# Will this change to a Trainium2 kernel pass its check?

The kernel runs 3 model parts in a row (eva02, sana, gemma270) on the 8 cores of one Trainium2 chip. It is written with Tile and Bass and kept as a source tree under src/, which a build step joins into one file. The check builds it, runs it in the instruction-level simulator with the race detector on, and compares the outputs with a reference. The source before the change passes.

## The change

~~~diff
--- a/src/common/consts.py
+++ b/src/common/consts.py
@@ -18,6 +18,7 @@
     for name, n, dtype in (("ones", 128, BF16), ("ones32", 128, FP32), ("zero", 8, FP32), ("minus_half", 16, FP32), ("spare", 8, FP32)):
         c[name] = shelf.put(name, [128, n], dtype)
     c["hot"] = shelf.put("hot", [128, 4, 128], BF16)
+    c["spare_row"] = c["hot"].rearrange("p a b -> p (a b)")
 def load(m, lane):
     table = m.nc.inline_tensor(np.concatenate([np.eye(128, dtype=np.float32), swap_matrix()], axis=1), name="eye_swap")
     m.preload("Exp")
@@ -78,8 +79,7 @@
             whole = source.shape[0] // 128
             batch.add(lane, self.raw[at : at + whole, :], source[0 : whole * 128].rearrange("(n p) -> n p", p=128))
             if whole < n:
-                rest = source[whole * 128 :]
-                batch.add(lane, self.raw[at + whole : at + n, 0 : rest.shape[0]], rest.unsqueeze(0))
+                batch.add(lane, self.raw[at + whole : at + n, :], source[-128 + source.shape[0] :].unsqueeze(0))
         self.loaded = batch.all
     def turn(self, bank):
         m = self.m
--- a/src/common/exchange.py
+++ b/src/common/exchange.py
@@ -53,6 +53,7 @@
             else:
                 g.sem_inc(here, ENGINES)
         self.sent[name] = (here, ENGINES, None)
+        m.named.append(whole)
         return there
     def await_at_first(self, there, whole):
         m, s = self.m, self.m.nc.sync
--- a/src/common/machine.py
+++ b/src/common/machine.py
@@ -59,10 +59,10 @@
         self.psum.free = [None] * 8
         before = {i.name for i in self.nc.all_instructions()}
         with self.tc.tile_critical(name=name, done=done):
-            self.also = {}
+            self.also, self.named = {}, []
             yield self
             body = [i for i in self.nc.all_instructions() if i.name not in before]
-            mine = [*self.sbuf.touched(body), self.psum.t[:]]
+            mine = [*self.sbuf.touched(body), self.psum.t[:], *self.named]
             for lane in self.lanes[:4]:
                 if lane.n:
                     done[(lane.sem, lane.n)] = mine
--- a/src/common/norm.py
+++ b/src/common/norm.py
@@ -1,7 +1,6 @@
 from concourse import mybir
 from src.common.arena import FP32
 OP = mybir.AluOpType
-ACT = mybir.ActivationFunctionType
 def rsqrt(m, out, var, eps, after):
     m.dve.wait(after)
     m.pool.wait(m.dve.mark(m.nc.vector.tensor_scalar(out, var, eps, None, OP.add)), m.const["ones_at"])
@@ -13,23 +12,16 @@
         self.stats = shelf.put(f"{name}_stats", [128, pieces, 6], FP32)
         self.mv = shelf.put(f"{name}_mv", [128, 2], FP32)
         self.rstd = shelf.put(f"{name}_rstd", [128, 1], FP32)
-        self.nmr = shelf.put(f"{name}_nmr", [128, 1], FP32)
     def piece(self, i, view, *after):
         self.m.dve.wait(*after)
         self.last = self.m.dve.mark(self.m.nc.vector.bn_stats(self.stats[:, i, :], view))
         return self.last
-    def close(self, eps, for_act=True):
+    def close(self, eps):
         m, v = self.m, self.m.nc.vector
         m.dve.wait(self.last)
-        flat = self.stats.rearrange("p a b -> p (a b)")
-        self.ready = rsqrt(m, self.rstd, self.mv[:, 1:2], eps, m.dve.mark(v.bn_aggr(self.mv, flat)))
-        m.dve.wait(self.ready)
-        if for_act:
-            self.ready_act = m.dve.mark(v.tensor_scalar(self.nmr, self.mv[:, 0:1], self.rstd, -1.0, OP.mult, OP.mult))
-    def rows_dve(self, out, in_):
+        self.joined = m.dve.mark(v.bn_aggr(self.mv, self.stats.rearrange("p a b -> p (a b)")))
+        self.ready = rsqrt(m, self.rstd, self.mv[:, 1:2], eps, self.joined)
+    def rows(self, out, in_):
         self.m.dve.wait(self.ready)
         return self.m.dve.mark(self.m.nc.vector.tensor_scalar(out, in_, self.mv[:, 0:1], self.rstd, OP.subtract, OP.mult))
-    def rows_act(self, out, in_):
-        self.m.act.wait(self.ready_act)
-        return self.m.act.mark(self.m.nc.scalar.activation(out, in_, ACT.Identity, bias=self.nmr, scale=self.rstd))
 
--- a/src/common/stream.py
+++ b/src/common/stream.py
@@ -32,6 +32,11 @@
         load = self.by_name[name]
         self.m.pe.wait(load.ready)
         return self.view(load, part)
+    def use_all(self, name, n):
+        load = self.by_name[name]
+        self.m.pe.wait(load.ready)
+        tiles = sum(shape[1] for _, shape, _ in load.parts)
+        return self.slots[load.slot][:, 0 : tiles * n].rearrange("p (k n) -> p k n", n=n)
     def done(self, name, mark):
         self.by_name[name].freed = mark
     def hold(self, name, *marks):
--- a/src/common/turn.py
+++ b/src/common/turn.py
@@ -12,8 +12,8 @@
 def out_scaled(m, lane, bank, pieces, after):
     lane.wait(after)
     marks = []
-    for at, dst, scale, bias in pieces:
-        src = m.psum.half_words(bank)[0 : dst.shape[0], at : at + dst.shape[1]]
+    for at, dst, scale, bias, *rows in pieces:
+        src = m.psum.half_words(bank)[rows[0] if rows else slice(0, 128), at : at + dst.shape[1]]
         if lane is m.act:
             inst = m.nc.scalar.activation(dst, src, ACT.Identity, bias=bias, scale=scale)
         else:
@@ -27,17 +27,14 @@
     mark = lane.mark(inst)
     m.bank_free(mark, bank)
     return mark
-def own_tokens(m, z, z_marks, out, tiles, banks, scale, bias):
-    marks = [None] * tiles
-    for base in range(0, tiles, 8):
-        for half, lane in ((0, m.act), (1, m.dve)):
-            mine = [k for k in range(base + half, min(base + 8, tiles), 2)]
-            if not mine:
-                continue
-            bank = banks[(base // 8 * 2 + half) % len(banks)]
-            done = blocks(m, bank, [z[:, k * 128 : (k + 1) * 128] for k in mine], [z_marks(k) for k in mine])
-            pieces = [(i * 128, out[:, k, :], scale(k), bias(k)) for i, k in enumerate(mine)]
-            for k, mark in zip(mine, out_scaled(m, lane, bank, pieces, done)):
-                marks[k] = mark
-    return marks
+def normalized(m, moments, x, z, out, pieces, scale, bias, again=()):
+    marks = {}
+    for ks, bank, lane in pieces:
+        cols = slice(ks[0] * 128, ks[-1] * 128 + 128)
+        done = moments.rows(z[:, cols], x[:, cols])
+        turned = blocks(m, bank, [z[:, k * 128 : (k + 1) * 128] for k in ks], [done])
+        places = [(i, k) for i, k in enumerate(ks)] + [(ks.index(b), k) for b, k in again if b in ks]
+        got = out_scaled(m, lane, bank, [(i * 128, out[:, k, :], scale(k), bias(k)) for i, k in places], turned)
+        marks |= {k: mark for (_, k), mark in zip(places, got)}
+    return [marks[k] for k in sorted(marks)]
 
--- /dev/null
+++ b/src/common/warm.py
@@ -0,0 +1,7 @@
+def keep(m, bank, count, *after):
+    m.pe.wait(*after)
+    m.bank_wait(bank)
+    for _ in range(count):
+        inst = m.nc.tensor.matmul(m.psum.bank(bank), m.const["eye"], m.const["spare_row"], start=True, stop=True)
+    m.bank_free(m.pe.mark(inst), bank)
+
--- a/src/eva02/attend.py
+++ b/src/eva02/attend.py
@@ -60,17 +60,17 @@
         peaks.find(m, L, 0, tile, 2 * (tile % 3))
         if tile == 4:
             peaks.to_row(m, L, 0, 0, 6)
-    peaks.find(m, L, 1, 0, 4)
+    peaks.find(m, L, 1, 0, 4, False)
     peaks.to_row(m, L, 0, 1, 7)
     after_rows()
     scores(m, L, 0)
     scores(m, L, 1)
-    peaks.find(m, L, 1, 1, 6)
+    peaks.find(m, L, 1, 1, 6, False)
     for step in range(16):
         values(m, L, step)
         if step < 6:
             scores(m, L, step + 2)
-            peaks.find(m, L, 1, step + 2, 6)
+            peaks.find(m, L, 1, step + 2, 6, False)
         elif step == 6:
             peaks.to_row(m, L, 1, 0, 6)
             peaks.to_row(m, L, 1, 1, 7)
--- a/src/eva02/config.py
+++ b/src/eva02/config.py
@@ -6,6 +6,6 @@
 CHUNK = 448
 HID_CHUNKS = HID // CHUNK
 HID_KT = -(-HID // 128)
-LAST = HID - 128 * (HID_KT - 1)
+OLD = 128 * HID_KT - HID
 SCORE_SCALE = 0.125
 
--- a/src/eva02/ffn.py
+++ b/src/eva02/ffn.py
@@ -33,21 +33,17 @@
     m.dve.wait(last)
     L.half_at = getattr(L, "half_at", []) + [m.dve.mark(m.nc.vector.bn_aggr(L.half[:, g, :], L.stats[g].rearrange("p a b -> p (a b)")))]
     L.peer_half_at = getattr(L, "peer_half_at", []) + [m.exchange.to_peer(f"half{g}", L.half_peer[1 - g], L.half[:, g, :], [L.half_at[g]])]
-def down(m, L, rows, g, base, between=lambda i: None):
-    marks = [None, None]
-    for i in range(4):
-        last = i == 3
-        ks = (9, 10) if last else range(3 * i, 3 * i + 3)
-        parts = [m.stream.use(f"e_down{i}", p) for p in range(2 if last else 1)]
-        rhs = (lambda k, cols: parts[k - 9][:, cols]) if last else (lambda k, cols: parts[0][:, k - 3 * i, cols])
-        lhs = lambda k: L.zhT[0 : (C.LAST if k == 10 else 128), g, k, :]
-        for half in range(2):
-            cols = slice(half * 512, half * 512 + 512)
-            bias = rows.row("eva02_b_down", half * 512, half * 512 + 512) if last and g == 0 else None
-            marks[half] = dense.group(m, base + half, 512, lhs, lambda k: rhs(k, cols), ks, bias, lambda k: L.zhT_at[g][k], i == 0, last)
-        if g == 0:
-            m.stream.done(f"e_down{i}", marks[1])
-        between(i)
+def down(m, L, rows, g, base, between=lambda half: None):
+    marks = []
+    views = [m.stream.use_all(f"e_down{i}", C.D) for i in range(4)]
+    for half in range(2):
+        cols = slice(half * 512, half * 512 + 512)
+        bias = rows.row("eva02_b_down", half * 512, half * 512 + 512) if g == 0 else None
+        rhs = lambda k: views[k // 3][:, k % 3, cols]
+        marks.append(dense.group(m, base + half, 512, lambda k: L.zhT[:, g, k, :], rhs, range(C.HID_KT), bias, lambda k: L.zhT_at[g][k]))
+        between(half)
+    for i in range(4 if g == 0 else 0):
+        m.stream.done(f"e_down{i}", marks[1])
     return marks
 def send_part(m, L, marks, base):
     sent = []
--- a/src/eva02/hidden.py
+++ b/src/eva02/hidden.py
@@ -24,14 +24,14 @@
         L.zh_at[g].append(m.dve.mark(inst))
 def turned(m, L, g, cols, banks, lanes):
     L.zhT_at[g] = [None] * C.HID_KT
+    spans = [(k * 128, k * 128 + 128) for k in range(C.HID_KT - 1)] + [(C.HID - 128, C.HID)]
     for i, (bank, lane) in enumerate(zip(banks, lanes)):
         ks = range(4 * i, min(4 * i + 4, C.HID_KT))
-        blocks = [L.zh[:, g, k * 128 : min((k + 1) * 128, C.HID)] for k in ks]
-        done = turn.blocks(m, bank, blocks, [L.zh_at[g][min((ks[-1] * 128 + 127) // C.CHUNK, C.HID_CHUNKS - 1)]])
+        done = turn.blocks(m, bank, [L.zh[:, g, a:b] for a, b in spans[ks[0] : ks[-1] + 1]], [L.zh_at[g][(spans[ks[-1]][1] - 1) // C.CHUNK]])
         pieces = []
         for j, k in enumerate(ks):
-            n = blocks[j].shape[1]
-            pieces.append((j * 128, L.zhT[0:n, g, k, :], cols.col("eva02_g_hid", k)[0:n, :], cols.col("eva02_b_hid", k)[0:n, :]))
+            rows = slice(C.OLD if k == C.HID_KT - 1 else 0, 128)
+            pieces.append((j * 128, L.zhT[rows, g, k, :], cols.col("eva02_g_hid", k)[rows, :], cols.col("eva02_b_hid", k)[rows, :], rows))
         for k, mark in zip(ks, turn.out_scaled(m, lane, bank, pieces, done)):
             L.zhT_at[g][k] = mark
 
--- a/src/eva02/layer.py
+++ b/src/eva02/layer.py
@@ -1,3 +1,5 @@
+from src.common import warm
+from src.eva02 import config as C
 from src.eva02 import attend, ffn, hidden, norm_in, project, qkv, rope, tokens
 def fill(m, L):
     g, pool = m.nc.gpsimd, m.pool
@@ -8,6 +10,9 @@
             pool.wait(pool.mark(g.memset(L.arm[n][other, h, :], value)))
     L.arm_filled = pool.so_far
     L.va_ones = pool.mark(g.memset(L.va, 1.0))
+def clear_old(m, L):
+    for g in range(2):
+        m.dve.mark(m.nc.vector.memset(L.zhT[0 : C.OLD, g, C.HID_KT - 1, :], 0.0))
 def begin(m, L):
     L.rstd_at, L.z_at, L.turned, L.hT_at = {}, {}, {}, {0: [], 1: []}
     L.raw_at, L.products_at, L.turn_free, L.turns, L.arm_at, L.row_at, L.peak_at, L.mix_at = {}, {}, [None, None], 0, {}, {}, {}, {}
@@ -44,15 +49,17 @@
     rope.combine(m, L, "q", 1)
     qkv.keep_v(m, L, 1)
 def rest(m, L, cols, rows, with_half):
+    clear_old(m, L)
     marks = project.project(m, L, rows)
     project.residual(m, L, marks)
     project.turn_own(m, L, cols)
     ffn.gate_up(m, L, rows)
     L.zh_at, L.zhT_at = {}, {}
     hidden.normalize(m, L, 1)
+    warm.keep(m, 3, 8, L.half_at[1])
     hidden.turned(m, L, 1, cols, (4, 5, 6), (m.act, m.dve, m.act))
     hidden.normalize(m, L, 0)
-    own_turned = lambda i: i == 1 and hidden.turned(m, L, 0, cols, (7, 4, 5), (m.act, m.dve, m.act))
+    own_turned = lambda half: half == 0 and hidden.turned(m, L, 0, cols, (7, 4, 5), (m.act, m.dve, m.act))
     marks = ffn.down(m, L, rows, 1, 0, own_turned)
     ffn.send_part(m, L, marks, 0)
     m.stream.hold("s_o0", L.part_at)
--- a/src/eva02/peaks.py
+++ b/src/eva02/peaks.py
@@ -1,22 +1,26 @@
 from concourse import mybir
 OP = mybir.AluOpType
 ROW = (64, 0)
-def find(m, L, h, tile, pair):
-    q, k = L.arm["q"], L.arm["k"]
+def find(m, L, h, tile, pair, whole=True):
+    q, k, v = L.arm["q"], L.arm["k"], m.nc.vector
+    done = []
     for half in range(2):
         m.pe.wait(L.arm_at["q", tile // 4], L.arm_at["k", half])
         m.bank_wait(pair + half)
         rhs = k[:, h, half * 512 : half * 512 + 512]
-        inst = m.nc.tensor.matmul(m.psum.bank(pair + half), q[:, h, tile * 128 : (tile + 1) * 128], rhs, start=True, stop=True)
-    m.dve.wait(m.pe.mark(inst))
-    both = m.psum.banks(pair, 2).rearrange("p a b -> p (a b)")
-    mark = L.peak_at[h, tile] = m.dve.mark(m.nc.vector.tensor_reduce(L.peak[:, h, tile : tile + 1], both, mybir.AxisListType.X, OP.max))
-    m.bank_free(mark, pair, pair + 1)
+        done.append(m.pe.mark(m.nc.tensor.matmul(m.psum.bank(pair + half), q[:, h, tile * 128 : (tile + 1) * 128], rhs, start=True, stop=True)))
+    for half in range(1 if whole else 2):
+        m.dve.wait(done[1] if whole else done[half])
+        src = m.psum.banks(pair, 2).rearrange("p a b -> p (a b)") if whole else m.psum.bank(pair + half)
+        mark = m.dve.mark(v.tensor_reduce(L.peak[:, h, tile, half : half + 1], src, mybir.AxisListType.X, OP.max))
+        m.bank_free(mark, *((pair, pair + 1) if whole else (pair + half,)))
+    L.peak_at[h, tile] = mark
 def to_row(m, L, h, half, bank):
     tiles = range(half * 4, half * 4 + 4)
     four = slice(half * 4, half * 4 + 4)
-    m.pool.wait(L.peak_at[h, tiles[-1]])
-    m.pe.wait(m.pool.mark(m.nc.gpsimd.tensor_copy(L.peak16[:, h, four], L.peak[:, h, four])))
+    m.dve.wait(L.peak_at[h, tiles[-1]])
+    first, second = L.peak[:, h, four, 0], L.peak[:, h, four, h]
+    m.pe.wait(m.dve.mark(m.nc.vector.tensor_tensor(L.peak16[:, h, four], first, second, OP.max)))
     m.bank_wait(bank)
     row = slice(ROW[h], ROW[h] + 1)
     for i, t in enumerate(tiles):
--- a/src/eva02/plan.py
+++ b/src/eva02/plan.py
@@ -15,7 +15,7 @@
         self.arm = {"q": w.put("qa", [128, 2, C.TOKENS], BF16), "k": w.put("ka", [128, 2, C.TOKENS], BF16)}
         self.va = w.put("va", [128, 8, 2, 66], BF16)
         self.p = w.put("p", [128, 3, C.TOKENS], BF16)
-        self.peak = w.put("peak", [128, 2, 8], FP32)
+        self.peak = w.put("peak", [128, 2, 8, 2], FP32)
         self.peak16 = w.put("peak16", [128, 2, 8], BF16)
         self.over = w.put("over", [128, 2, 8], FP32)
         self.mix = w.put("mix", [128, 8, 128], BF16)
@@ -55,7 +55,7 @@
             out.append(Load(f"e_{n}{c}", [(0, [128, C.KT, C.CHUNK], ktiles(w[n], c * C.CHUNK, (c + 1) * C.CHUNK))]))
     for i in range(3):
         out.append(Load(f"e_down{i}", [(0, [128, 3, C.D], ktiles(w["down"][i * 384 : (i + 1) * 384, :], 0, C.D))]))
-    tail = [(0, [128, C.D], w["down"][1152:1280, :]), (C.D, [C.LAST, C.D], w["down"][1280:1344, :])]
+    tail = [(0, [128, 1, C.D], ktiles(w["down"][1152:1280, :], 0, C.D)), (C.D, [128, 1, C.D], ktiles(w["down"][C.HID - 128 :, :], 0, C.D))]
     out.append(Load("e_down3", tail))
     return out
 
--- a/src/eva02/project.py
+++ b/src/eva02/project.py
@@ -1,21 +1,18 @@
 from concourse import mybir
-from src.common import dense, turn
+from src.common import dense, turn, warm
 from src.common.norm import Moments
 from src.eva02 import config as C
 OP = mybir.AluOpType
 def trade(m, L):
     L.recv_at = m.exchange.spread("mix", L.recv, L.mixT, L.mixT_at, rearrange="R p (S t) -> S p R t")
 def project(m, L, rows):
-    marks = [None, None]
+    marks = []
+    views = [m.stream.use(f"e_o{i}") for i in range(3)]
+    for half in range(2):
+        cols = slice(half * 512, half * 512 + 512)
+        bias = rows.row("eva02_b_o", half * 512, half * 512 + 512)
+        marks.append(dense.group(m, half, 512, lambda k: L.recv[:, k, :], lambda k: views[k // 3][:, k % 3, cols], range(8), bias, lambda k: L.recv_at))
     for i in range(3):
-        w = m.stream.use(f"e_o{i}")
-        ks = range(i * 3, min(i * 3 + 3, 8))
-        for half in range(2):
-            cols = slice(half * 512, half * 512 + 512)
-            bias = rows.row("eva02_b_o", half * 512, half * 512 + 512) if i == 2 else None
-            marks[half] = dense.group(
-                m, half, 512, lambda k: L.recv[:, k, :], lambda k: w[:, k - i * 3, cols], ks, bias, lambda k: L.recv_at, i == 0, i == 2
-            )
         m.stream.done(f"e_o{i}", marks[1])
     return marks
 def residual(m, L, marks):
@@ -27,14 +24,14 @@
         done = m.dve.mark(m.nc.vector.tensor_tensor(L.x1[:, cols], m.psum.bank(half), L.own[:, cols], OP.add))
         m.bank_free(done, half)
         L.mo.piece(half, L.x1[:, cols], done)
+        warm.keep(m, 7, 4, marks[half], done)
     L.mo.close(C.EPS)
-    L.z_own = [L.mo.rows_dve(L.z[:, 0:512], L.x1[:, 0:512]), L.mo.rows_act(L.z[:, 512:1024], L.x1[:, 512:1024])]
+    warm.keep(m, 7, 4, L.mo.joined)
 def turn_own(m, L, cols):
     m.act.wait(cols.ready)
     m.dve.wait(cols.ready)
-    own = turn.own_tokens(
-        m, L.z, lambda k: L.z_own[k // 4], L.zT[0], C.KT, (2, 3), lambda k: cols.col("eva02_g_m", k), lambda k: cols.col("eva02_b_m", k)
-    )
-    peer = m.exchange.to_peer("zT", L.zT[1], L.zT[0], own[-2:])
+    pieces = [((0, 1, 2, 3), 2, m.act), ((4, 5, 6, 7), 3, m.dve)]
+    own = turn.normalized(m, L.mo, L.x1, L.z, L.zT[0], pieces, lambda k: cols.col("eva02_g_m", k), lambda k: cols.col("eva02_b_m", k))
+    peer = m.exchange.to_peer("zT", L.zT[1], L.zT[0], [own[3], own[7]])
     L.zT_at = [own, [peer] * C.KT]
 
--- a/src/gemma270/layer.py
+++ b/src/gemma270/layer.py
@@ -1,9 +1,8 @@
 from src.gemma270 import attend, ffn, project, qkv
-def attention(m, L, y1_at, meanwhile):
+def attention(m, L, y1_at):
     qkv.tokens(m, L, y1_at)
     qkv.project(m, L)
     qkv.heads(m, L)
-    meanwhile()
     attend.scores(m, L)
     attend.softmax(m, L)
     attend.values(m, L)
--- a/src/sana/config.py
+++ b/src/sana/config.py
@@ -5,7 +5,7 @@
 CHUNKS = D // CHUNK
 UP = [(a, min(a + CHUNK, HID)) for a in range(0, HID, CHUNK)]
 HID_KT = -(-HID // 128)
-LAST = HID - 128 * (HID_KT - 1)
+OLD = 128 * HID_KT - HID
 WITH_SUM = HEAD + 1
 GROUPS = HEADS // 4
 STATE = GROUPS * WITH_SUM
--- a/src/sana/ffn.py
+++ b/src/sana/ffn.py
@@ -3,38 +3,40 @@
 from src.sana import config as C
 OP = mybir.AluOpType
 ACT = mybir.ActivationFunctionType
+def clear_old(m, L):
+    for g in range(2):
+        m.dve.mark(m.nc.vector.memset(L.hidT[0 : C.OLD, g, C.HID_KT - 1, :], 0.0))
 def up(m, L, cols):
     L.hidT_at = [[None] * C.HID_KT for _ in range(2)]
     for g, tokens in enumerate((L.hT, L.hT_peer)):
         for c, (a, b) in enumerate(C.UP):
             w = m.stream.use(f"s_up{c}")
             bank = (4 * g + c) % 4
-            tiles = [slice(x, min(x + 128, b - a)) for x in range(0, b - a, 128)]
+            tiles = [slice(x, x + 128) for x in range(0, b - a - 127, 128)]
+            if tiles[-1].stop < b - a:
+                tiles.append(slice(b - a - 128, b - a))
             ready = lambda k: L.h2T_at[k] if g == 0 else L.peer_at
             done = dense.turned(m, bank, lambda k, t: w[:, k, t], lambda k: tokens[:, k, :], tiles, range(C.KT), ready)
             if g == 1:
                 m.stream.done(f"s_up{c}", done)
             m.act.wait(done, cols.ready)
-            for i, t in enumerate(tiles):
-                k, n = a // 128 + i, t.stop - t.start
-                src = m.psum.bank(bank)[0:n, i * 128 : (i + 1) * 128]
-                bias = cols.col("sana_b_mup", k)[0:n, :]
-                L.hidT_at[g][k] = m.act.mark(m.nc.scalar.activation(L.hidT[0:n, g, k, :], src, ACT.Gelu_apprx_tanh, bias=bias, scale=1.0))
+            for i in range(len(tiles)):
+                k = a // 128 + i
+                rows = slice(C.OLD if k == C.HID_KT - 1 else 0, 128)
+                src = m.psum.bank(bank)[rows, i * 128 : (i + 1) * 128]
+                bias = cols.col("sana_b_mup", k)[rows, :]
+                L.hidT_at[g][k] = m.act.mark(m.nc.scalar.activation(L.hidT[rows, g, k, :], src, ACT.Gelu_apprx_tanh, bias=bias, scale=1.0))
             m.bank_free(L.hidT_at[g][k], bank)
 def down(m, L, rows, g, base):
-    marks = [None] * 3
-    for i in range(4):
-        last = i == 3
-        parts = [m.stream.use(f"s_down{i}", p) for p in range(2 if last else 1)]
-        ks = (9, 10, 11) if last else range(3 * i, 3 * i + 3)
-        lhs = lambda k: L.hidT[0 : (C.LAST if k == 11 else 128), g, k, :]
-        for c in range(3):
-            cols = slice(c * C.CHUNK, (c + 1) * C.CHUNK)
-            bias = rows.row("sana_b_mdown", c * C.CHUNK, (c + 1) * C.CHUNK) if last and g == 0 else None
-            rhs = lambda k: parts[1][:, cols] if k == 11 else parts[0][:, k - 3 * i, cols]
-            marks[c] = dense.group(m, base + c, C.CHUNK, lhs, rhs, ks, bias, lambda k: L.hidT_at[g][k], i == 0, last)
-        if g == 0:
-            m.stream.done(f"s_down{i}", marks[2])
+    views = [m.stream.use_all(f"s_down{i}", C.D) for i in range(4)]
+    marks = []
+    for c in range(3):
+        cols = slice(c * C.CHUNK, (c + 1) * C.CHUNK)
+        bias = rows.row("sana_b_mdown", c * C.CHUNK, (c + 1) * C.CHUNK) if g == 0 else None
+        rhs = lambda k: views[k // 3][:, k % 3, cols]
+        marks.append(dense.group(m, base + c, C.CHUNK, lambda k: L.hidT[:, g, k, :], rhs, range(C.HID_KT), bias, lambda k: L.hidT_at[g][k]))
+    for i in range(4 if g == 0 else 0):
+        m.stream.done(f"s_down{i}", marks[2])
     return marks
 def send_part(m, L, marks, base):
     sent = []
--- a/src/sana/layer.py
+++ b/src/sana/layer.py
@@ -1,7 +1,9 @@
+from src.common import warm
 from src.sana import config as C, ffn, mix, norm_in, project, qkv
-def run(m, L, cols, rows, after_norm, meanwhile):
+def run(m, L, cols, rows, meanwhile):
     L.m1.close(C.EPS)
-    after_norm()
+    warm.keep(m, 7, 4)
+    warm.keep(m, 7, 4, L.m1.joined)
     norm_in.turned(m, L, cols)
     m.dve.mark(m.nc.vector.memset(L.part, 0.0))
     qkv.keys(m, L, rows)
@@ -12,6 +14,7 @@
     mix.total(m, L, got)
     meanwhile()
     mix.shares(m, L)
+    ffn.clear_old(m, L)
     project.project(m, L, rows)
     project.turned(m, L, cols)
     ffn.up(m, L, cols)
--- a/src/sana/norm_in.py
+++ b/src/sana/norm_in.py
@@ -7,18 +7,10 @@
         L.m1.piece(2, L.y0[:, 0:128], after)
     L.m1.piece(half, L.y0[:, half * 512 : half * 512 + 512], after)
 def turned(m, L, cols):
-    z_at = [L.m1.rows_dve(L.z[:, 0:512], L.y0[:, 0:512]), L.m1.rows_act(L.z[:, 512:1024], L.y0[:, 512:1024])]
-    L.hT_at = [None] * C.KT
-    g = lambda k: cols.col("sana_g_a", k)
-    b = lambda k: cols.col("sana_b_a", k)
-    for half, lane in ((0, m.act), (1, m.dve)):
-        mine = list(range(half, 8, 2))
-        lane.wait(cols.ready)
-        done = turn.blocks(m, 4 + half, [L.z[:, k * 128 : (k + 1) * 128] for k in mine], z_at)
-        pieces = [(i * 128, L.hT[:, k, :], g(k), b(k)) for i, k in enumerate(mine)]
-        if half == 0:
-            mine.append(8)
-            pieces.append((0, L.hT[:, 8, :], g(8), b(8)))
-        for k, mark in zip(mine, turn.out_scaled(m, lane, 4 + half, pieces, done)):
-            L.hT_at[k] = mark
+    m.act.wait(cols.ready)
+    m.dve.wait(cols.ready)
+    pieces = [((0, 1, 2, 3), 4, m.act), ((4, 5, 6, 7), 5, m.dve)]
+    L.hT_at = turn.normalized(
+        m, L.m1, L.y0, L.z, L.hT, pieces, lambda k: cols.col("sana_g_a", k), lambda k: cols.col("sana_b_a", k), [(0, 8)]
+    )
 
--- a/src/sana/plan.py
+++ b/src/sana/plan.py
@@ -43,7 +43,7 @@
         out.append(Load(f"s_up{c}", [(0, [128, C.KT, b - a], ktiles(w["mup"], a, b))]))
     for i in range(3):
         out.append(Load(f"s_down{i}", [(0, [128, 3, C.D], ktiles(w["mdown"][i * 384 : (i + 1) * 384, :], 0, C.D))]))
-    tail = [(0, [128, 2, C.D], ktiles(w["mdown"][1152:1408, :], 0, C.D)), (2 * C.D, [C.LAST, C.D], w["mdown"][1408:1440, :])]
+    tail = [(0, [128, 2, C.D], ktiles(w["mdown"][1152:1408, :], 0, C.D)), (2 * C.D, [128, 1, C.D], ktiles(w["mdown"][C.HID - 128 :, :], 0, C.D))]
     out.append(Load("s_down3", tail))
     return out
 
--- a/src/sana/project.py
+++ b/src/sana/project.py
@@ -1,5 +1,5 @@
 from concourse import mybir
-from src.common import dense, turn
+from src.common import dense, turn, warm
 from src.common.norm import Moments
 from src.sana import config as C
 OP = mybir.AluOpType
@@ -17,13 +17,13 @@
                 mark = m.dve.mark(m.nc.vector.tensor_tensor(L.x1[:, lo:hi], m.psum.bank(c)[:, lo - a : hi - a], y, OP.add))
         m.bank_free(mark, c)
         L.m2.piece(c, L.x1[:, a:b], mark)
+    warm.keep(m, 7, 4, mark)
     L.m2.close(C.EPS)
+    warm.keep(m, 7, 4, L.m2.joined)
 def turned(m, L, cols):
-    z = [L.m2.rows_dve(L.z[:, 0:640], L.x1[:, 0:640]), L.m2.rows_act(L.z[:, 640:1152], L.x1[:, 640:1152])]
     m.act.wait(cols.ready)
     m.dve.wait(cols.ready)
-    own = L.h2T_at = turn.own_tokens(
-        m, L.z, lambda k: z[k // 5], L.hT, C.KT, (4, 5, 6, 7), lambda k: cols.col("sana_g_m", k), lambda k: cols.col("sana_b_m", k)
-    )
-    L.peer_at = m.exchange.to_peer("s_hT", L.hT_peer, L.hT, own[-2:])
+    pieces = [((0, 1, 2), 4, m.act), ((3, 4, 5), 5, m.dve), ((6, 7, 8), 6, m.act)]
+    L.h2T_at = turn.normalized(m, L.m2, L.x1, L.z, L.hT, pieces, lambda k: cols.col("sana_g_m", k), lambda k: cols.col("sana_b_m", k))
+    L.peer_at = m.exchange.to_peer("s_hT", L.hT_peer, L.hT, [L.h2T_at[5], L.h2T_at[8]])
 
--- a/src/schedule.py
+++ b/src/schedule.py
@@ -62,20 +62,21 @@
         eva02.rest(m, E, cols, rows, lambda half, mark: norm_in.moments(m, S, half, mark))
         load_cache(m, G, "v", [E.recv_at])
         m.stream.issue(upto="s_up0")
+        there = [m.exchange.to_first("y0", y0_all, E.y, E.y_at)]
     with m.section("sana"):
         m.preload("Gelu_apprx_tanh")
-        there = []
         def while_state_travels():
             gemma_tables.build(m, G, gcols)
             for i in range(len(cache.GROUPS)):
                 cache.turn_keys(m, G, i, 3 + i % 4, (m.act, m.dve)[i % 2])
-        sana.run(m, S, scols, rows, lambda: there.append(m.exchange.to_first("y0", y0_all, E.y, E.y_at)), while_state_travels)
+        sana.run(m, S, scols, rows, while_state_travels)
         m.stream.issue()
         m.exchange.await_at_first(there[0], y0_all)
     store(nc, outs[0], y0_all, E.y)
     with m.section("gemma270_attention"):
         m.preload("Exp")
-        gemma.attention(m, G, S.y_at, lambda: there.append(m.exchange.to_first("y1", y1_all, S.y, [S.y_at])))
+        there.append(m.exchange.to_first("y1", y1_all, S.y, [S.y_at]))
+        gemma.attention(m, G, S.y_at)
         m.exchange.await_at_first(there[1], y1_all)
     store(nc, outs[1], y1_all, S.y)
     with m.section("gemma270_rest"):
~~~

## Review

The diff adds ffn.clear_old, a vector memset of L.hidT rows 0 to C.OLD with no wait, placed between mix.shares and project.project in src/sana/layer.py. Where is hidT placed, and which lines of src/ put tiles on shelves that it could share bytes with?

~~~text
$ grep -rnE '\.put\(|hidT|zhT|Shelf\(|shelf\(|\.after\(|\.over\(' src
src/sana/plan.py:9:        w = Shelf(m.sbuf, "s", "work")
src/sana/plan.py:10:        self.z = w.put("z", [128, C.D], BF16)
src/sana/plan.py:11:        self.hT = w.put("hT", [128, C.KT, 128], BF16)
src/sana/plan.py:12:        self.x1 = w.put("x1", [128, C.D], FP32)
src/sana/plan.py:13:        self.mix = w.put("mix", [128, C.D], BF16)
src/sana/plan.py:14:        self.mixT = w.put("mixT", [128, C.KT, 128], BF16)
src/sana/plan.py:15:        self.part = w.put("part", [128, 8 * C.SHARE], FP32)
src/sana/plan.py:16:        self.total = w.put("total", [128, C.SHARE], BF16)
src/sana/plan.py:17:        self.den = w.put("den", [128, 4, C.GROUPS], FP32)
src/sana/plan.py:20:        w2 = Shelf(m.sbuf, "s", "work", mark)
src/sana/plan.py:21:        self.k = w2.put("k", [128, C.D], BF16)
src/sana/plan.py:22:        self.v = w2.put("v", [128, C.HEADS, C.WITH_SUM], BF16)
src/sana/plan.py:23:        self.qT = w2.put("qT", [128, C.KT, 128], BF16)
src/sana/plan.py:25:        w3 = Shelf(m.sbuf, "s", "work", mark)
src/sana/plan.py:26:        self.hidT = w3.put("hidT", [128, 2, C.HID_KT, 128], BF16)
src/sana/plan.py:27:        self.y = w3.put("y", [128, C.D], BF16)
src/sana/plan.py:28:        self.sent = w3.put("sent", [128, C.D], BF16)
src/sana/ffn.py:7:    L.hidT_at = [[None] * C.HID_KT for _ in range(2)]
src/sana/ffn.py:22:                L.hidT_at[g][k] = m.act.mark(m.nc.scalar.activation(L.hidT[0:n, g, k, :], src, ACT.Gelu_apprx_tanh, bias=bias, scale=1.0))
src/sana/ffn.py:23:            m.bank_free(L.hidT_at[g][k], bank)
src/sana/ffn.py:30:        lhs = lambda k: L.hidT[0 : (C.LAST if k == 11 else 128), g, k, :]
src/sana/ffn.py:35:            marks[c] = dense.group(m, base + c, C.CHUNK, lhs, rhs, ks, bias, lambda k: L.hidT_at[g][k], i == 0, last)
src/schedule.py:32:    shelf = Shelf(m.sbuf, "c", "const")
src/common/norm.py:13:        self.stats = shelf.put(f"{name}_stats", [128, pieces, 6], FP32)
src/common/norm.py:14:        self.mv = shelf.put(f"{name}_mv", [128, 2], FP32)
src/common/norm.py:15:        self.rstd = shelf.put(f"{name}_rstd", [128, 1], FP32)
src/common/norm.py:16:        self.nmr = shelf.put(f"{name}_nmr", [128, 1], FP32)
src/common/consts.py:14:    c["raw"] = shelf.put("raw", [128, 256], FP32)
src/common/consts.py:16:    c["pair"] = shelf.put("pair", [128, 256], BF16)
src/common/consts.py:19:        c[name] = shelf.put(name, [128, n], dtype)
src/common/consts.py:20:    c["hot"] = shelf.put("hot", [128, 4, 128], BF16)
src/common/consts.py:42:        self.t = shelf.put("rows", [128, width], BF16)
src/common/consts.py:67:        self.raw = shelf.put(f"stage_{group}", [128, 128], BF16)
src/common/consts.py:68:        self.t = shelf.put(f"cols_{group}", [128, total], FP32)
src/gemma270/plan.py:11:        w = Shelf(s, "g", "work", 35840)
src/gemma270/plan.py:12:        self.one_plus = w.put("one_plus", [128, 20], FP32)
src/gemma270/plan.py:13:        self.gain = w.put("gain", [128, 5, 2], FP32)
src/gemma270/plan.py:14:        self.rot = w.put("rot", [128, 2, 5, 2], FP32)
src/gemma270/plan.py:15:        self.xT = w.put("xT", [128, C.KT, 2], FP32)
src/gemma270/plan.py:16:        self.sq = w.put("sq", [128, 80], FP32)
(103 lines in all)
~~~

The grep put hidT first on shelf w3 and k, v, qT on shelf w2, both opened in "work" at the same mark (src/sana/plan.py:20-28), so the memset may land on k, v, qT or what lies behind them. What are the sizes and offsets, and what sits at rows 0 to C.OLD of the last k tile?

~~~text
$ cat -n src/sana/plan.py | sed -n '1,50p'
1	from src.common.arena import BF16, FP32, Shelf, region_start
2	from src.common.stream import Load
3	from src.sana import config as C
4	Y0_AT = 27904
5	class Plan:
6	    def __init__(self, m, y0):
7	        self.y0 = y0
8	        assert y0.tensor.manual_sbuf_range[0] == region_start("work") + Y0_AT
9	        w = Shelf(m.sbuf, "s", "work")
10	        self.z = w.put("z", [128, C.D], BF16)
11	        self.hT = w.put("hT", [128, C.KT, 128], BF16)
12	        self.x1 = w.put("x1", [128, C.D], FP32)
13	        self.mix = w.put("mix", [128, C.D], BF16)
14	        self.mixT = w.put("mixT", [128, C.KT, 128], BF16)
15	        self.part = w.put("part", [128, 8 * C.SHARE], FP32)
16	        self.total = w.put("total", [128, C.SHARE], BF16)
17	        self.den = w.put("den", [128, 4, C.GROUPS], FP32)
18	        self.shelf = w
19	        mark = w.at + 1024
20	        w2 = Shelf(m.sbuf, "s", "work", mark)
21	        self.k = w2.put("k", [128, C.D], BF16)
22	        self.v = w2.put("v", [128, C.HEADS, C.WITH_SUM], BF16)
23	        self.qT = w2.put("qT", [128, C.KT, 128], BF16)
24	        assert w2.at <= Y0_AT, w2.at
25	        w3 = Shelf(m.sbuf, "s", "work", mark)
26	        self.hidT = w3.put("hidT", [128, 2, C.HID_KT, 128], BF16)
27	        self.y = w3.put("y", [128, C.D], BF16)
28	        self.sent = w3.put("sent", [128, C.D], BF16)
29	        assert w3.at <= Y0_AT, w3.at
30	        self.hT_peer = m.exchange.box("s_hT_peer", [128, C.KT, 128], BF16)
31	        self.part_peer = m.exchange.box("s_part_peer", [128, C.D], BF16)
32	        self.shares = m.exchange.box("s_shares", [128, 8, C.SHARE], FP32)
33	        self.state = m.exchange.box("s_state", [128, 8 * C.SHARE], BF16)
34	def ktiles(w, a, b):
35	    return w[:, a:b].rearrange("(k p) n -> p k n", p=128)
36	def loads(ins):
37	    w = {k: ins["sana_w_" + k] for k in ("q", "k", "v", "o", "mup", "mdown")}
38	    out = []
39	    for n in "kvqo":
40	        for c in range(C.CHUNKS):
41	            out.append(Load(f"s_{n}{c}", [(0, [128, C.KT, C.CHUNK], ktiles(w[n], c * C.CHUNK, (c + 1) * C.CHUNK))]))
42	    for c, (a, b) in enumerate(C.UP):
43	        out.append(Load(f"s_up{c}", [(0, [128, C.KT, b - a], ktiles(w["mup"], a, b))]))
44	    for i in range(3):
45	        out.append(Load(f"s_down{i}", [(0, [128, 3, C.D], ktiles(w["mdown"][i * 384 : (i + 1) * 384, :], 0, C.D))]))
46	    tail = [(0, [128, 2, C.D], ktiles(w["mdown"][1152:1408, :], 0, C.D)), (2 * C.D, [C.LAST, C.D], w["mdown"][1408:1440, :])]
47	    out.append(Load("s_down3", tail))
48	    return out
~~~

plan.py:20-29 showed the shelf of hidT and the shelf of k, v and qT starting from one mark; offsets still need C.D, HEADS, WITH_SUM, KT and HID_KT. The diff puts clear_old right after mix.shares: which engine last reads qT or v there, and has vector waited for the end of those reads?

~~~text
$ cat -n src/sana/mix.py | sed -n '1,70p'
1	from concourse import mybir
2	from src.common import turn
3	from src.sana import config as C
4	OP = mybir.AluOpType
5	def trade(m, L):
6	    return m.exchange.spread("shares", L.shares, L.part, [L.part_at], rearrange="R p (S c) -> S p R c")
7	def total(m, L, got):
8	    m.dve.wait(got)
9	    with m.nc.allow_low_precision("the sum is fp32, the result is a matmul operand"):
10	        inst = m.nc.vector.tensor_reduce(L.total, L.shares.rearrange("p r c -> p c r"), mybir.AxisListType.X, OP.add)
11	    L.state_at = m.exchange.spread("state", L.state, L.total, [m.dve.mark(inst)], repeat="R p c -> S p (R c)")
12	    m.stream.hold("s_down0", L.state_at)
13	def shares(m, L):
14	    v, t = m.nc.vector, m.nc.tensor
15	    m.pe.wait(L.state_at, L.qT_at)
16	    inst = [None] * 4
17	    for j in range(4):
18	        m.bank_wait(j)
19	    for g in range(C.GROUPS):
20	        for j in range(4):
21	            rows, at = slice(32 * j, 32 * j + 32), slice(g * C.WITH_SUM, (g + 1) * C.WITH_SUM)
22	            inst[j] = t.matmul(m.psum.bank(j)[:, at], L.qT[rows, g, :], L.state[rows, at], start=True, stop=True)
23	    done = [m.pe.mark(i) for i in inst]
24	    sums = [m.psum.bank(j, C.STATE).rearrange("p (g e) -> p g e", e=C.WITH_SUM) for j in range(4)]
25	    for j in range(4):
26	        m.dve.wait(done[j])
27	        mark = m.dve.mark(v.tensor_scalar(L.den[:, j, :], sums[j][:, :, C.HEAD], C.MIX_EPS, None, OP.add))
28	    m.dve.wait(mark)
29	    m.dve.wait(m.dve.mark(v.reciprocal(L.den, L.den)))
30	    out = L.mix.rearrange("p (g j e) -> p g j e", j=4, e=C.HEAD)
31	    for j in range(4):
32	        over = L.den[:, j, :].unsqueeze(2).to_broadcast([128, C.GROUPS, C.HEAD])
33	        mark = m.dve.mark(v.tensor_tensor(out[:, :, j, :], sums[j][:, :, 0 : C.HEAD], over, OP.mult))
34	        m.bank_free(mark, j)
35	    L.mixT_at = []
36	    for bank, lane, ks in ((4, m.act, range(0, 5)), (5, m.dve, range(5, 9))):
37	        done = turn.blocks(m, bank, [L.mix[:, k * 128 : (k + 1) * 128] for k in ks], [mark])
38	        src = m.psum.half_words(bank, len(ks) * 128).rearrange("p (k t) -> p k t", t=128)
39	        L.mixT_at.append(turn.out_plain(m, lane, L.mixT[:, ks[0] : ks[-1] + 1, :], src, bank, done))
~~~

mix.py:22-27 answered: PE reads qT for all four banks and vector waits done[0..3] before its later work, so the sana memset follows those reads; reads of v stay open. Next hazard: the y0 and y1 sends move earlier in the diff of src/schedule.py. Where are y0_all and y1_all put, and what precedes each send?

~~~text
$ cat -n src/schedule.py | sed -n '24,96p'
24	    y0_all = nc.dram_tensor("y0_all", [1024, 1024], outs[0].dtype)[:, :]
25	    y1_all = nc.dram_tensor("y1_all", [1024, 1152], outs[0].dtype)[:, :]
26	    m = Machine(tc, ins)
27	    m.stream, m.exchange = Stream(m), Exchange(m)
28	    m.stream.plan(eva_loads(ins) + sana_loads(ins) + gemma_loads(ins))
29	    E = EvaPlan(m)
30	    S = SanaPlan(m, E.y)
31	    G = GemmaPlan(m, S.y)
32	    shelf = Shelf(m.sbuf, "c", "const")
33	    consts.place(m, shelf)
34	    cols = consts.Columns(m, shelf, "e", EVA_COLS)
35	    scols = consts.Columns(m, shelf, "s", SANA_COLS)
36	    gcols = consts.Columns(m, shelf, "g", gemma_cols())
37	    rows = consts.Rows(m, shelf, 2496)
38	    with m.section("eva02"):
39	        consts.load(m, m.act)
40	        tokens.load_trig(m, E)
41	        tokens.load_all(m, E)
42	        consts.build(m)
43	        for x in (cols, scols, gcols):
44	            x.clear()
45	        cols.load(m.act)
46	        eva02.begin(m, E)
47	        eva02.fill(m, E)
48	        tokens.tables(m, E)
49	        cols.turn(3)
50	        eva02.projections(m, E, cols)
51	        attend.run(m, E, cols, rows.clear)
52	        m.preload("Silu")
53	        m.stream.issue(upto=m.stream.loads[14].name)
54	        load_cache(m, G, "k", E.early_free)
55	        tokens.load_own(m, E)
56	        rows.load(m.sp, ROWS)
57	        scols.load(m.sp)
58	        gcols.load(m.sp)
59	        project.trade(m, E)
60	        scols.turn(3)
61	        gcols.turn(4)
62	        eva02.rest(m, E, cols, rows, lambda half, mark: norm_in.moments(m, S, half, mark))
63	        load_cache(m, G, "v", [E.recv_at])
64	        m.stream.issue(upto="s_up0")
65	    with m.section("sana"):
66	        m.preload("Gelu_apprx_tanh")
67	        there = []
68	        def while_state_travels():
69	            gemma_tables.build(m, G, gcols)
70	            for i in range(len(cache.GROUPS)):
71	                cache.turn_keys(m, G, i, 3 + i % 4, (m.act, m.dve)[i % 2])
72	        sana.run(m, S, scols, rows, lambda: there.append(m.exchange.to_first("y0", y0_all, E.y, E.y_at)), while_state_travels)
73	        m.stream.issue()
74	        m.exchange.await_at_first(there[0], y0_all)
75	    store(nc, outs[0], y0_all, E.y)
76	    with m.section("gemma270_attention"):
77	        m.preload("Exp")
78	        gemma.attention(m, G, S.y_at, lambda: there.append(m.exchange.to_first("y1", y1_all, S.y, [S.y_at])))
79	        m.exchange.await_at_first(there[1], y1_all)
80	    store(nc, outs[1], y1_all, S.y)
81	    with m.section("gemma270_rest"):
82	        m.preload("Gelu_apprx_tanh")
83	        gemma.rest(m, G)
84	        m.exchange.settle()
85	    nc.sync.dma_start(out=outs[2][:, :], in_=G.rows[0:16, :])
~~~

The diff adds m.named.append(whole) in src/common/exchange.py in to_first, the send to the first core. Which queue and semaphores carry to_first, and what does it wait for?

~~~text
$ cat -n src/common/exchange.py | sed -n '1,80p'
1	from concourse.replica_groups import get_cc_xor_peer_info, get_hbm_peer
2	from src.common.arena import WIDTH
3	ARMS, CORES = 128, 8
4	ENGINES = 8
5	def route_to_first(logical):
6	    peer = get_cc_xor_peer_info(logical, logical % CORES)
7	    mask, kept = peer.peer_dma_mask, 0
8	    for bit in range(16):
9	        if mask >> bit & 1 and kept.bit_count() < ENGINES:
10	            kept |= 1 << bit
11	    assert kept.bit_count() == ENGINES
12	    return peer.peer_pid, peer.peer_routing_id, kept
13	class Exchange:
14	    PAIR_ENGINES = 16
15	    def __init__(self, m):
16	        self.m = m
17	        self.at = 0
18	        self.sent = {}
19	    def box(self, name, shape, dtype):
20	        n = WIDTH[dtype]
21	        for d in shape[1:]:
22	            n *= d
23	        t = self.m.sbuf.place(name, shape, dtype, "mail", self.at)
24	        self.at += -(-n // 32) * 32
25	        return t
26	    def semaphores(self, name):
27	        return self.m.tc.alloc_semaphore(f"{name}_there"), self.m.tc.alloc_semaphore(f"{name}_here")
28	    def spread(self, name, out, in_, after, **pattern):
29	        m = self.m
30	        there, here = self.semaphores(name)
31	        m.pool.wait(*after)
32	        m.nc.gpsimd.remote_dma_broadcast_einops(out, in_, remote_sem=there, local_sem=here, **pattern)
33	        self.sent[name] = (here, m.nc.gpsimd.remote_dma_broadcast_local_sem_inc, None)
34	        return (there, 16, None)
35	    def to_peer(self, name, out, in_, after):
36	        m, g = self.m, self.m.nc.gpsimd
37	        there, here = self.semaphores(name)
38	        m.pool.wait(*after)
39	        for arm in g.switch_core_id(n=ARMS):
40	            peer = get_hbm_peer(arm.pa)
41	            assert peer.peer_dma_mask.bit_count() == self.PAIR_ENGINES
42	            g.remote_dma(out, in_, there, here, peer.peer_pid, peer.peer_routing_id, peer.peer_dma_mask)
43	        self.sent[name] = (here, self.PAIR_ENGINES, None)
44	        return (there, self.PAIR_ENGINES, None)
45	    def to_first(self, name, whole, in_, after):
46	        m, g = self.m, self.m.nc.gpsimd
47	        there, here = self.semaphores(name)
48	        m.pool.wait(*after)
49	        for arm in g.switch_core_id(n=ARMS):
50	            rank = arm.logical % CORES
51	            if rank:
52	                g.remote_dma(whole[rank * 128 : (rank + 1) * 128, :], in_, there, here, *route_to_first(arm.logical))
53	            else:
54	                g.sem_inc(here, ENGINES)
55	        self.sent[name] = (here, ENGINES, None)
56	        return there
57	    def await_at_first(self, there, whole):
58	        m, s = self.m, self.m.nc.sync
59	        total = (CORES - 1) * ENGINES
60	        s.wait_ge(there, (s.partition_id() == 0) * total)
61	        s.clobber_nop([s.lower_ap(whole)])
62	        m.also[m.sp.mark(s.nop())] = [whole]
63	    def settle(self, *arrivals):
64	        self.m.pool.wait(*self.sent.values(), *arrivals)
~~~

schedule.py:24-25 put y0_all and y1_all in DRAM, so they share no SBUF bytes; exchange.py:45-62 sends on gpsimd after pool.wait and awaits on sync through m.also. With the y0 send in section eva02 and its await in sana, how do section, done, also and the lane marks carry y0_all across?

~~~text
$ cat -n src/common/machine.py | sed -n '1,80p'
1	from contextlib import contextmanager
2	from concourse import mybir
3	from src.common import arena
4	class Lane:
5	    def __init__(self, tc, engine, name):
6	        self.e = engine
7	        self.sem = tc.alloc_semaphore(f"{name}_count")
8	        self.n, self.seen, self.section = 0, {}, None
9	    def enter(self, section):
10	        self.n, self.section = 0, section
11	        self.seen = {k: v for k, v in self.seen.items() if k[1] is None}
12	    def mark(self, inst):
13	        inst.then_inc(self.sem, 1)
14	        self.n += 1
15	        return (self.sem, self.n, self.section)
16	    @property
17	    def so_far(self):
18	        return (self.sem, self.n, self.section)
19	    def wait(self, *marks):
20	        for m in marks:
21	            if isinstance(m, list):
22	                self.wait(*m)
23	            elif m is not None and m[2] in (None, self.section):
24	                sem, value, section = m
25	                key = (id(sem), section)
26	                if self.seen.get(key, 0) < value:
27	                    self.e.wait_ge(sem, value)
28	                    self.seen[key] = value
29	class Batch:
30	    def __init__(self, tc, name):
31	        self.sem = tc.alloc_semaphore(name)
32	        self.n = 0
33	    def add(self, lane, out, in_):
34	        lane.e.dma_start(out=out, in_=in_).then_inc(self.sem, 16)
35	        self.n += 16
36	    @property
37	    def all(self):
38	        return (self.sem, self.n, None)
39	class Machine:
40	    def __init__(self, tc, ins):
41	        nc = tc.nc
42	        self.tc, self.nc, self.ins = tc, nc, ins
43	        self.pe = Lane(tc, nc.tensor, "pe")
44	        self.act = Lane(tc, nc.scalar, "act")
45	        self.dve = Lane(tc, nc.vector, "dve")
46	        self.pool = Lane(tc, nc.gpsimd, "pool")
47	        self.sp = Lane(tc, nc.sync, "sp")
48	        self.lanes = (self.pe, self.act, self.dve, self.pool, self.sp)
49	        self.sbuf = arena.Sbuf(nc)
50	        self.psum = arena.Psum(nc)
51	        self.const = {}
52	        self.stream = None
53	        self.exchange = None
54	    @contextmanager
55	    def section(self, name):
56	        done = {}
57	        for lane in self.lanes:
58	            lane.enter(name)
59	        self.psum.free = [None] * 8
60	        before = {i.name for i in self.nc.all_instructions()}
61	        with self.tc.tile_critical(name=name, done=done):
62	            self.also = {}
63	            yield self
64	            body = [i for i in self.nc.all_instructions() if i.name not in before]
65	            mine = [*self.sbuf.touched(body), self.psum.t[:]]
66	            for lane in self.lanes[:4]:
67	                if lane.n:
68	                    done[(lane.sem, lane.n)] = mine
69	            for (sem, value, _), tensors in self.also.items():
70	                done[(sem, value)] = tensors
71	    def preload(self, function):
72	        self.nc.scalar.preload_act_table(getattr(mybir.ActivationFunctionType, function))
73	    def bank_wait(self, bank):
74	        self.pe.wait(self.psum.free[bank])
75	    def bank_free(self, mark, *banks):
76	        for b in banks:
77	            self.psum.free[b] = mark
~~~

exchange.py:45-62 and schedule.py:62-74 showed where the y0 send and wait lie. In the diff both ffn.py files (with use_all) and src/eva02/project.py (with use) take the views of several stream loads before their matmuls, and done comes after the last of these. How many slots has the stream, and what does issue demand of the slot's previous load?

~~~text
$ cat -n src/common/stream.py | sed -n '1,75p'
1	from src.common import arena
2	from src.common.arena import BF16
3	class Load:
4	    def __init__(self, name, parts):
5	        self.name, self.parts = name, parts
6	        self.ready = self.freed = self.slot = None
7	        self.after = ()
8	class Stream:
9	    def __init__(self, m):
10	        self.m = m
11	        ring = m.sbuf.place("ring", [128, arena.SLOTS, arena.SLOT_BYTES // 2], BF16, "ring", 0)
12	        self.slots = [ring[:, i, :] for i in range(arena.SLOTS)]
13	        self.sems = [m.tc.alloc_semaphore(f"slot{i}") for i in range(arena.SLOTS)]
14	        self.level = [0] * arena.SLOTS
15	        self.loads, self.issued, self.by_name = [], 0, {}
16	    def plan(self, loads):
17	        for load in loads:
18	            i = len(self.loads)
19	            load.slot = i % arena.SLOTS
20	            self.level[load.slot] += 16 * len(load.parts)
21	            load.ready = (self.sems[load.slot], self.level[load.slot], None)
22	            self.loads.append(load)
23	            self.by_name[load.name] = load
24	    def view(self, load, part):
25	        at, shape, _ = load.parts[part]
26	        n = 1
27	        for d in shape[1:]:
28	            n *= d
29	        flat = self.slots[load.slot][0 : shape[0], at : at + n]
30	        return flat if len(shape) == 2 else flat.rearrange("p (a b) -> p a b", b=shape[2])
31	    def use(self, name, part=0):
32	        load = self.by_name[name]
33	        self.m.pe.wait(load.ready)
34	        return self.view(load, part)
35	    def done(self, name, mark):
36	        self.by_name[name].freed = mark
37	    def hold(self, name, *marks):
38	        self.by_name[name].after = marks
39	    def issue(self, upto=None):
40	        lane = self.m.sp
41	        while self.issued < len(self.loads):
42	            i = self.issued
43	            load = self.loads[i]
44	            if i >= arena.SLOTS:
45	                lane.wait(self.loads[i - arena.SLOTS].freed)
46	            lane.wait(*load.after)
47	            for part, (_, _, source) in enumerate(load.parts):
48	                lane.e.dma_start(out=self.view(load, part), in_=source).then_inc(self.sems[load.slot], 16)
49	            self.issued += 1
50	            if load.name == upto:
51	                return
~~~

machine.py:19-28 showed that marks of another section are skipped and marks of the current one are waited for unless already seen; stream.py:44-46 waits the previous occupant's freed mark, and the slot count is not shown. The other new memset, zhT in eva02 clear_old, opens rest without a wait, and peak grows: where does src/eva02/plan.py put zhT, peak, mixT and recv?

~~~text
$ cat -n src/eva02/plan.py | sed -n '1,62p'
1	from src.common.arena import BF16, FP32, Shelf
2	from src.eva02 import config as C
3	from src.common.stream import Load
4	class Plan:
5	    def __init__(self, m):
6	        s, place = m.sbuf, m.sbuf.place
7	        self.x = place("e_x", [128, 8, C.D], BF16, "early", 0)
8	        self.hT = place("e_hT", [128, C.KT, C.TOKENS], BF16, "early", 16384)
9	        w = Shelf(s, "e", "work")
10	        self.cosT = w.put("cosT", [128, C.TOKENS], BF16)
11	        self.sinT = w.put("sinT", [128, C.TOKENS], BF16)
12	        self.raw = {"q": w.put("qb", [128, C.TOKENS], BF16), "k": w.put("kb", [128, C.TOKENS], BF16)}
13	        self.t1 = w.put("t1", [128, 2, 512], BF16)
14	        self.t2 = w.put("t2", [128, 2, 512], BF16)
15	        self.arm = {"q": w.put("qa", [128, 2, C.TOKENS], BF16), "k": w.put("ka", [128, 2, C.TOKENS], BF16)}
16	        self.va = w.put("va", [128, 8, 2, 66], BF16)
17	        self.p = w.put("p", [128, 3, C.TOKENS], BF16)
18	        self.peak = w.put("peak", [128, 2, 8], FP32)
19	        self.peak16 = w.put("peak16", [128, 2, 8], BF16)
20	        self.over = w.put("over", [128, 2, 8], FP32)
21	        self.mix = w.put("mix", [128, 8, 128], BF16)
22	        self.trig = w.put("trig", [128, 2, 8, 32], BF16)
23	        self.xstats = w.put("xstats", [128, 8, 2, 6], FP32)
24	        self.mv = w.put("mv", [128, 8, 2], FP32)
25	        self.rstd = w.put("rstd", [128, 8], FP32)
26	        self.mixT = place("e_mixT", [128, C.TOKENS], BF16, "work", 38368)
27	        self.own = place("e_own", [128, C.D], BF16, "work", 40416)
28	        self.recv = m.exchange.box("e_recv", [128, 8, 128], BF16)
29	        f = Shelf(s, "f", "work")
30	        self.x1 = f.put("x1", [128, C.D], FP32)
31	        self.z = f.put("z", [128, C.D], BF16)
32	        self.zT = [f.put("zT", [128, C.KT, 128], BF16), m.exchange.box("f_zT_peer", [128, C.KT, 128], BF16)]
33	        self.silu = f.put("silu", [128, 2, C.CHUNK], FP32)
34	        self.hid = f.put("hid", [128, 2, C.HID], FP32)
35	        self.zh = f.put("zh", [128, 2, C.HID], BF16)
36	        self.y = f.put("y", [128, C.D], BF16)
37	        self.zhT = f.put("zhT", [128, 2, C.HID_KT, 128], BF16)
38	        self.part = f.put("part", [128, C.D], BF16)
39	        self.stats = [f.put(f"stats{g}", [128, C.HID_CHUNKS, 6], FP32) for g in range(2)]
40	        self.half = f.put("half", [128, 2, 2], FP32)
41	        self.both = f.put("both", [128, 2, 4], FP32)
42	        self.hrstd = f.put("hrstd", [128, 2], FP32)
43	        self.half_peer = [m.exchange.box(f"f_half_peer{g}", [128, 2], FP32) for g in range(2)]
44	        self.part_peer = m.exchange.box("f_part_peer", [128, C.D], BF16)
45	        self.ffn_shelf = f
46	def ktiles(w, a, b):
47	    return w[:, a:b].rearrange("(k p) n -> p k n", p=128)
48	def loads(ins):
49	    w = {k: ins["eva02_w_" + k] for k in ("q", "k", "v", "o", "gate", "up", "down")}
50	    out = [Load("e_qkv", [(i * 1024, [128, 8, 128], ktiles(w[n], 0, 128)) for i, n in enumerate("qkv")])]
51	    for i, (a, b) in enumerate(((0, 3), (3, 6), (6, 8))):
52	        out.append(Load(f"e_o{i}", [(0, [128, b - a, C.D], ktiles(w["o"][a * 128 : b * 128, :], 0, C.D))]))
53	    for c in range(C.HID_CHUNKS):
54	        for n in ("gate", "up"):
55	            out.append(Load(f"e_{n}{c}", [(0, [128, C.KT, C.CHUNK], ktiles(w[n], c * C.CHUNK, (c + 1) * C.CHUNK))]))
56	    for i in range(3):
57	        out.append(Load(f"e_down{i}", [(0, [128, 3, C.D], ktiles(w["down"][i * 384 : (i + 1) * 384, :], 0, C.D))]))
58	    tail = [(0, [128, C.D], w["down"][1152:1280, :]), (C.D, [C.LAST, C.D], w["down"][1280:1344, :])]
59	    out.append(Load("e_down3", tail))
60	    return out
~~~

src/eva02/plan.py:9-37 placed peak, mixT, recv and zhT: the w shelf and the zhT tail must be compared once the put rounding is known. The diff also inserts warm.keep on bank 3 after gate_up and moves the y0 send to the end of section eva02, still with E.y_at. Which banks does gate_up free and with whose marks, and what does E.y_at hold?

~~~text
$ cat -n src/eva02/ffn.py | sed -n '1,80p'
1	from concourse import mybir
2	from src.common import dense
3	from src.eva02 import config as C
4	OP = mybir.AluOpType
5	ACT = mybir.ActivationFunctionType
6	PAIRS = ((4, 5), (6, 7), (0, 1))
7	def gate_up(m, L, rows):
8	    silu_free = [None, None]
9	    for n in range(2 * C.HID_CHUNKS):
10	        g, c = divmod(n, C.HID_CHUNKS)
11	        banks = PAIRS[n % 3]
12	        a, b = c * C.CHUNK, (c + 1) * C.CHUNK
13	        marks = {}
14	        for bank, name in zip(banks, ("gate", "up")):
15	            w = m.stream.use(f"e_{name}{c}")
16	            bias = rows.row(f"eva02_b_{name}", a, b)
17	            marks[name] = dense.group(m, bank, C.CHUNK, lambda k: L.zT[g][:, k, :], lambda k: w[:, k, :], range(C.KT), bias, lambda k: L.zT_at[g][k])
18	            if g == 1:
19	                m.stream.done(f"e_{name}{c}", marks[name])
20	        s = L.silu[:, n % 2, :]
21	        m.act.wait(marks["gate"], silu_free[n % 2])
22	        act = m.act.mark(m.nc.scalar.activation(s, m.psum.bank(banks[0], C.CHUNK), ACT.Silu, bias=m.const["zero"][:, 0:1], scale=1.0))
23	        m.bank_free(act, banks[0])
24	        m.dve.wait(act, marks["up"])
25	        done = m.dve.mark(m.nc.vector.tensor_tensor(L.hid[:, g, a:b], s, m.psum.bank(banks[1], C.CHUNK), OP.mult))
26	        m.bank_free(done, banks[1])
27	        silu_free[n % 2] = done
28	        m.dve.wait(done)
29	        last = m.dve.mark(m.nc.vector.bn_stats(L.stats[g][:, c, :], L.hid[:, g, a:b]))
30	        if c == C.HID_CHUNKS - 1:
31	            share_moments(m, L, g, last)
32	def share_moments(m, L, g, last):
33	    m.dve.wait(last)
34	    L.half_at = getattr(L, "half_at", []) + [m.dve.mark(m.nc.vector.bn_aggr(L.half[:, g, :], L.stats[g].rearrange("p a b -> p (a b)")))]
35	    L.peer_half_at = getattr(L, "peer_half_at", []) + [m.exchange.to_peer(f"half{g}", L.half_peer[1 - g], L.half[:, g, :], [L.half_at[g]])]
36	def down(m, L, rows, g, base, between=lambda i: None):
37	    marks = [None, None]
38	    for i in range(4):
39	        last = i == 3
40	        ks = (9, 10) if last else range(3 * i, 3 * i + 3)
41	        parts = [m.stream.use(f"e_down{i}", p) for p in range(2 if last else 1)]
42	        rhs = (lambda k, cols: parts[k - 9][:, cols]) if last else (lambda k, cols: parts[0][:, k - 3 * i, cols])
43	        lhs = lambda k: L.zhT[0 : (C.LAST if k == 10 else 128), g, k, :]
44	        for half in range(2):
45	            cols = slice(half * 512, half * 512 + 512)
46	            bias = rows.row("eva02_b_down", half * 512, half * 512 + 512) if last and g == 0 else None
47	            marks[half] = dense.group(m, base + half, 512, lhs, lambda k: rhs(k, cols), ks, bias, lambda k: L.zhT_at[g][k], i == 0, last)
48	        if g == 0:
49	            m.stream.done(f"e_down{i}", marks[1])
50	        between(i)
51	    return marks
52	def send_part(m, L, marks, base):
53	    sent = []
54	    for half, lane in ((0, m.act), (1, m.dve)):
55	        cols = slice(half * 512, half * 512 + 512)
56	        lane.wait(marks[half])
57	        inst = (m.nc.scalar.copy if lane is m.act else m.nc.vector.tensor_copy)(L.part[:, cols], m.psum.bank(base + half))
58	        sent.append(lane.mark(inst))
59	        m.bank_free(sent[-1], base + half)
60	    L.part_at = m.exchange.to_peer("part", L.part_peer, L.part, sent)
61	def finish(m, L, marks, base, with_half):
62	    v = m.nc.vector
63	    m.dve.wait(L.part_at)
64	    m.dve.wait(m.dve.mark(v.tensor_tensor(L.x1, L.x1, L.part_peer, OP.add)))
65	    L.y_at = []
66	    for half in range(2):
67	        cols = slice(half * 512, half * 512 + 512)
68	        m.dve.wait(marks[half])
69	        L.y_at.append(m.dve.mark(v.tensor_tensor(L.y[:, cols], m.psum.bank(base + half), L.x1[:, cols], OP.add)))
70	        m.bank_free(L.y_at[-1], base + half)
71	        with_half(half, L.y_at[-1])
~~~

The diff makes hot the warm operand through spare_row and loads the last 128 elements of each ragged column source into a full row. Who fills hot and raw, how are they cleared, and does any source fall short of 128?

~~~text
$ cat -n src/common/consts.py | sed -n '10,89p'
10	        p[i, i + 1] = 1.0
11	    return p
12	def place(m, shelf):
13	    c = m.const
14	    c["raw"] = shelf.put("raw", [128, 256], FP32)
15	    c["eye32"] = c["raw"][:, 0:128]
16	    c["pair"] = shelf.put("pair", [128, 256], BF16)
17	    c["eye"], c["swap"] = c["pair"][:, 0:128], c["pair"][:, 128:256]
18	    for name, n, dtype in (("ones", 128, BF16), ("ones32", 128, FP32), ("zero", 8, FP32), ("minus_half", 16, FP32), ("spare", 8, FP32)):
19	        c[name] = shelf.put(name, [128, n], dtype)
20	    c["hot"] = shelf.put("hot", [128, 4, 128], BF16)
21	def load(m, lane):
22	    table = m.nc.inline_tensor(np.concatenate([np.eye(128, dtype=np.float32), swap_matrix()], axis=1), name="eye_swap")
23	    m.preload("Exp")
24	    batch = Batch(m.tc, "eye_load")
25	    batch.add(lane, m.const["raw"], table[:, :])
26	    m.const["eye32_at"] = batch.all
27	def build(m):
28	    nc, c = m.nc, m.const
29	    for name, value in (("ones", 1.0), ("ones32", 1.0), ("zero", 0.0), ("minus_half", -0.5)):
30	        c["ones_at"] = m.pool.mark(nc.gpsimd.memset(c[name], value))
31	    m.pool.wait(c["ones_at"])
32	    m.pool.mark(nc.gpsimd.tensor_tensor(c["spare"][:, 0:1], c["ones32"][:, 0:1], c["minus_half"][:, 0:1], OP.pow))
33	    hot = c["hot"]
34	    m.dve.wait(m.dve.mark(nc.vector.memset(hot, 0.0)))
35	    for i in range(4):
36	        c["hot_at"] = m.dve.mark(nc.vector.memset(hot[32 * i : 32 * i + 1, i, :], 1.0))
37	    m.dve.wait(c["eye32_at"])
38	    c["eye_at"] = m.dve.mark(nc.vector.tensor_copy(c["pair"], c["raw"]))
39	class Rows:
40	    def __init__(self, m, shelf, width):
41	        self.m = m
42	        self.t = shelf.put("rows", [128, width], BF16)
43	        self.at = {}
44	    def clear(self):
45	        self.zeroed = self.m.pool.mark(self.m.nc.gpsimd.memset(self.t, 0.0))
46	    def load(self, lane, names):
47	        batch = Batch(self.m.tc, "rows")
48	        lane.wait(self.zeroed)
49	        for name, part, col in names:
50	            source = self.m.ins[name]
51	            n = source.shape[0]
52	            batch.add(lane, self.t[part : part + 1, col : col + n], source[:].unsqueeze(0))
53	            self.at[name] = (part, col)
54	        self.loaded = batch.all
55	    def row(self, name, a, b):
56	        part, col = self.at[name]
57	        self.m.pe.wait(self.loaded, self.m.const["hot_at"])
58	        return self.m.const["hot"][:, part // 32, :], self.t[:, col + a : col + b]
59	class Columns:
60	    def __init__(self, m, shelf, group, names):
61	        self.m, self.at, self.group = m, {}, group
62	        total = 0
63	        for name, n in names:
64	            self.at[name] = (total, n)
65	            total += n
66	        self.total = total
67	        self.raw = shelf.put(f"stage_{group}", [128, 128], BF16)
68	        self.t = shelf.put(f"cols_{group}", [128, total], FP32)
69	    def clear(self):
70	        self.zeroed = self.m.pool.mark(self.m.nc.gpsimd.memset(self.raw, 0.0))
71	    def load(self, lane):
72	        batch = Batch(self.m.tc, f"cols_{self.group}")
73	        lane.wait(self.zeroed)
74	        for name, (at, n) in self.at.items():
75	            source = self.m.ins[name]
76	            if len(source.shape) == 2:
77	                source = source[0, :]
78	            whole = source.shape[0] // 128
79	            batch.add(lane, self.raw[at : at + whole, :], source[0 : whole * 128].rearrange("(n p) -> n p", p=128))
80	            if whole < n:
81	                rest = source[whole * 128 :]
82	                batch.add(lane, self.raw[at + whole : at + n, 0 : rest.shape[0]], rest.unsqueeze(0))
83	        self.loaded = batch.all
84	    def turn(self, bank):
85	        m = self.m
86	        m.pe.wait(self.loaded, m.const["eye_at"])
87	        m.bank_wait(bank)
88	        out = m.psum.half_words(bank, self.total)
89	        done = m.pe.mark(m.nc.tensor.transpose(out, self.raw[0 : self.total, :], m.const["eye"][0 : self.total, 0 : self.total]))
~~~

ffn.py:22-31 frees gate_up's banks 4-7, 0 and 1 before warm.keep takes 3, and ffn.py:65-69 makes E.y_at a list of two vector marks; consts.py:34-36 fills hot whole, source lengths are not shown. Which column lists, shelf rounding, slot count, v readers and callers of the changed helpers do these names lead to?

~~~text
$ grep -rnE '"work"|out_scaled\(|SLOTS = |L\.v\b|_COLS = |def gemma_cols|rows_act|rows_dve|for_act|own_tokens|L\.peak\b|self\.at (\+)?= |ALIGN|// 32' src
src/sana/norm_in.py:10:    z_at = [L.m1.rows_dve(L.z[:, 0:512], L.y0[:, 0:512]), L.m1.rows_act(L.z[:, 512:1024], L.y0[:, 512:1024])]
src/sana/norm_in.py:22:        for k, mark in zip(mine, turn.out_scaled(m, lane, 4 + half, pieces, done)):
src/sana/project.py:22:    z = [L.m2.rows_dve(L.z[:, 0:640], L.x1[:, 0:640]), L.m2.rows_act(L.z[:, 640:1152], L.x1[:, 640:1152])]
src/sana/project.py:25:    own = L.h2T_at = turn.own_tokens(
src/sana/plan.py:8:        assert y0.tensor.manual_sbuf_range[0] == region_start("work") + Y0_AT
src/sana/plan.py:9:        w = Shelf(m.sbuf, "s", "work")
src/sana/plan.py:20:        w2 = Shelf(m.sbuf, "s", "work", mark)
src/sana/plan.py:25:        w3 = Shelf(m.sbuf, "s", "work", mark)
src/sana/qkv.py:20:    m.dve.mark(m.nc.vector.memset(L.v[:, :, C.HEAD : C.WITH_SUM], 1.0))
src/sana/qkv.py:24:        mark = m.dve.mark(m.nc.vector.tensor_copy(L.v[:, c * 12 : (c + 1) * 12, 0 : C.HEAD], src))
src/sana/qkv.py:33:        inst = m.nc.tensor.matmul(out, L.k[:, h * 32 : h * 32 + 32], L.v[:, h, :], start=True, stop=True)
src/schedule.py:12:EVA_COLS = [("eva02_g_a", 8), ("eva02_b_a", 8), ("eva02_g_m", 8), ("eva02_b_m", 8), ("eva02_g_hid", 11), ("eva02_b_hid", 11), ("eva02_b_q", 1), ("eva02_b_k", 1), ("eva02_b_v", 1)]
src/schedule.py:13:SANA_COLS = [("sana_g_a", 9), ("sana_b_a", 9), ("sana_g_m", 9), ("sana_b_m", 9), ("sana_b_q", 9), ("sana_b_mup", 12)]
src/common/turn.py:12:def out_scaled(m, lane, bank, pieces, after):
src/common/turn.py:30:def own_tokens(m, z, z_marks, out, tiles, banks, scale, bias):
src/common/turn.py:40:            for k, mark in zip(mine, out_scaled(m, lane, bank, pieces, done)):
src/common/norm.py:21:    def close(self, eps, for_act=True):
src/common/norm.py:27:        if for_act:
src/common/norm.py:29:    def rows_dve(self, out, in_):
src/common/norm.py:32:    def rows_act(self, out, in_):
src/common/arena.py:5:SLOT_BYTES, SLOTS = 7168, 15
src/common/arena.py:12:REGIONS["work"] = END - BASE - sum(REGIONS.values())
src/common/arena.py:40:        self.sbuf, self.prefix, self.region, self.at = sbuf, prefix, region, offset
src/common/arena.py:46:        self.at += -(-n // 32) * 32
src/common/consts.py:43:        self.at = {}
src/common/consts.py:58:        return self.m.const["hot"][:, part // 32, :], self.t[:, col + a : col + b]
src/common/exchange.py:17:        self.at = 0
src/common/exchange.py:24:        self.at += -(-n // 32) * 32
src/gemma270/plan.py:11:        w = Shelf(s, "g", "work", 35840)
src/gemma270/attend.py:31:    peak = L.peak.rearrange("p (b h) -> p b h", h=4)
src/gemma270/attend.py:36:    dve.wait(m.pe.mark(t.transpose(turned, L.peak, m.const["eye32"])))
src/gemma270/attend.py:68:                inst = t.matmul(m.psum.bank(1)[:, at : at + 4], L.v[:, b, tile, f, :], L.p[:, b, tile, :], start=tile == 0, stop=tile == T - 1)
src/eva02/norm_in.py:33:        L.hT_at[g] += turn.out_scaled(m, lane, 4 * g + i, pieces, L.turned[g, i])
src/eva02/project.py:31:    L.z_own = [L.mo.rows_dve(L.z[:, 0:512], L.x1[:, 0:512]), L.mo.rows_act(L.z[:, 512:1024], L.x1[:, 512:1024])]
src/eva02/project.py:35:    own = turn.own_tokens(
src/eva02/plan.py:9:        w = Shelf(s, "e", "work")
src/eva02/plan.py:26:        self.mixT = place("e_mixT", [128, C.TOKENS], BF16, "work", 38368)
src/eva02/plan.py:27:        self.own = place("e_own", [128, C.D], BF16, "work", 40416)
src/eva02/plan.py:29:        f = Shelf(s, "f", "work")
src/eva02/peaks.py:13:    mark = L.peak_at[h, tile] = m.dve.mark(m.nc.vector.tensor_reduce(L.peak[:, h, tile : tile + 1], both, mybir.AxisListType.X, OP.max))
(42 lines in all)
~~~

The grep showed 32-byte rounding (arena.py:46), SLOTS 15 (arena.py:5), v read by PE (sana/qkv.py:33), eva02 and sana column lists, not gemma's; two of 42 lines were cut. The diff's last up tile starts at b - a - 128 and overlaps its neighbour. Does dense.turned place outputs by index or by t.start, and how does group set start, stop and bank_wait?

~~~text
$ cat -n src/common/dense.py | sed -n '1,50p'
1	def group(m, bank, cols, lhs, rhs, tiles, bias=None, ready=lambda k: None, first=True, last=True):
2	    t = m.nc.tensor
3	    out = m.psum.bank(bank, cols)
4	    if first:
5	        m.bank_wait(bank)
6	    for i, k in enumerate(tiles):
7	        m.pe.wait(ready(k))
8	        inst = t.matmul(out, lhs(k), rhs(k), start=first and i == 0, stop=last and bias is None and i == len(tiles) - 1)
9	    if bias is not None:
10	        hot, row = bias
11	        inst = t.matmul(out, hot, row, start=False, stop=last)
12	    return m.pe.mark(inst)
13	def turned(m, bank, lhs, rhs, tiles, ks, ready=lambda k: None):
14	    m.bank_wait(bank)
15	    for i, tile in enumerate(tiles):
16	        for j, k in enumerate(ks):
17	            m.pe.wait(ready(k))
18	            w = lhs(k, tile)
19	            out = m.psum.bank(bank)[0 : w.shape[1], i * 128 : (i + 1) * 128]
20	            inst = m.nc.tensor.matmul(out, w, rhs(k), start=j == 0, stop=j == len(ks) - 1)
21	    return m.pe.mark(inst)
~~~

dense.py:19 places each tile by index i, so the overlapping up tile lands in its own 128 columns, and dense.py:1-12 defaults to start and stop in one group. Two grep lines, the gemma column list and Tile's treatment of the done lists stay unread. Does the check on the changed kernel bear out a pass?

## Verdict

1. Early memsets zero the padding rows of hidT and zhT; the ragged last tile becomes the last 128 rows; loops and sends move; warm matmuls are added.
2. Heaviest risk: hidT starts at the mark where the shelf of k, v, qT starts (sana/plan.py:19-26), so its tails fall on v and qT. PE reads v (qkv.py:33) before qT; vector waits all four done marks (mix.py:23-27) before clear_old. This risk is closed.
3. zhT: rounding is 32 (arena.py:46). With peak at 128 bytes the w shelf ends at 32512; zhT starts at 29952, and its tails are 29952+2560=32512 to 32768 and 35328 to 35584, below mixT at 38368. No overlap.
4. Later PE reads follow the memsets: normalized's vector marks come after them and PE waits those marks (diff, machine.py:12-28).
5. Ragged tile: outputs go by index (dense.py:19); zero rows cancel the repeated weights. Listed eva02 and sana columns fit; gemma's list is unread, weighed as likely harmless.
6. use_all: 15 slots (arena.py:5) hold the 14 eva loads; sana's down loads reuse slots freed by earlier sana loads (stream.py:44-45). No deadlock.
7. y0_all, y1_all are DRAM (schedule.py:24-25); the y0 send waits both E.y_at marks (ffn.py:65-69), and the await counts 7*8 on its own semaphore. named adds the tensor to done; Tile's acceptance is open, likely fine.
8. Warm banks pass bank_wait; hot is filled whole (consts.py:34).
Outcome: passes.

Forecast: passes.

## The check

~~~text
tile_stack_eva02_sana_gemma270.py: 42 modules, 1772 lines
Relative error of output 0 in the simulator: 4.702e-03
Relative error of output 1 in the simulator: 4.268e-03
Relative error of output 2 in the simulator: 5.590e-03
1 passed
~~~

## What the pass rests on

The check passed with relative errors up to 5.590e-03, which the forecast expected; a pass names no cause. The choice most at risk is the place of clear_old behind mix.shares, since hidT starts at the same mark as qT's shelf. Which calls stand around clear_old in src/sana/layer.py as it now reads?

~~~text
$ cat -n src/sana/layer.py | sed -n '1,35p'
1	from src.common import warm
2	from src.sana import config as C, ffn, mix, norm_in, project, qkv
3	def run(m, L, cols, rows, meanwhile):
4	    L.m1.close(C.EPS)
5	    warm.keep(m, 7, 4)
6	    warm.keep(m, 7, 4, L.m1.joined)
7	    norm_in.turned(m, L, cols)
8	    m.dve.mark(m.nc.vector.memset(L.part, 0.0))
9	    qkv.keys(m, L, rows)
10	    qkv.values(m, L, rows)
11	    qkv.state(m, L)
12	    got = mix.trade(m, L)
13	    qkv.queries(m, L, cols)
14	    mix.total(m, L, got)
15	    meanwhile()
16	    mix.shares(m, L)
17	    ffn.clear_old(m, L)
18	    project.project(m, L, rows)
19	    project.turned(m, L, cols)
20	    ffn.up(m, L, cols)
21	    ffn.send_part(m, L, ffn.down(m, L, rows, 1, 4), 4)
22	    ffn.finish(m, L, ffn.down(m, L, rows, 0, 0), 0)
~~~

sana/qkv.py:33 showed PE reading v, and mix.py:15 waits L.qT_at. Which engine writes qT, with which mark, and do those lines show vector waiting for that write before the point ahead of mix.shares?

~~~text
$ cat -n src/sana/qkv.py | sed -n '1,70p'
1	from concourse import mybir
2	from src.common import dense
3	from src.sana import config as C
4	ACT = mybir.ActivationFunctionType
5	OP = mybir.AluOpType
6	BANKS = {"k": 0, "v": 3}
7	def chunk(m, L, rows, n, c):
8	    w = m.stream.use(f"s_{n}{c}")
9	    bias = rows.row(f"sana_b_{n}", c * C.CHUNK, (c + 1) * C.CHUNK)
10	    done = dense.group(m, BANKS[n] + c, C.CHUNK, lambda k: L.hT[:, k, :], lambda k: w[:, k, :], range(C.KT), bias, lambda k: L.hT_at[k])
11	    m.stream.done(f"s_{n}{c}", done)
12	    return done
13	def keys(m, L, rows):
14	    for c in range(C.CHUNKS):
15	        m.act.wait(chunk(m, L, rows, "k", c))
16	        mark = m.act.mark(m.nc.scalar.activation(L.k[:, c * C.CHUNK : (c + 1) * C.CHUNK], m.psum.bank(c, C.CHUNK), ACT.Relu, bias=m.const["zero"][:, 0:1]))
17	        m.bank_free(mark, c)
18	    L.k_at = mark
19	def values(m, L, rows):
20	    m.dve.mark(m.nc.vector.memset(L.v[:, :, C.HEAD : C.WITH_SUM], 1.0))
21	    for c in range(C.CHUNKS):
22	        m.dve.wait(chunk(m, L, rows, "v", c))
23	        src = m.psum.bank(3 + c, C.CHUNK).rearrange("p (h e) -> p h e", e=C.HEAD)
24	        mark = m.dve.mark(m.nc.vector.tensor_copy(L.v[:, c * 12 : (c + 1) * 12, 0 : C.HEAD], src))
25	        m.bank_free(mark, 3 + c)
26	    L.v_at = mark
27	def state(m, L):
28	    m.pe.wait(L.k_at, L.v_at)
29	    m.bank_wait(6)
30	    for h in range(C.HEADS):
31	        g, j = divmod(h, 4)
32	        out = m.psum.bank(6)[32 * j : 32 * j + 32, g * C.WITH_SUM : (g + 1) * C.WITH_SUM]
33	        inst = m.nc.tensor.matmul(out, L.k[:, h * 32 : h * 32 + 32], L.v[:, h, :], start=True, stop=True)
34	    m.dve.wait(m.pe.mark(inst))
35	    L.part_at = m.dve.mark(m.nc.vector.tensor_copy(L.part[:, 0 : C.STATE], m.psum.bank(6, C.STATE)))
36	    m.bank_free(L.part_at, 6)
37	def queries(m, L, cols):
38	    L.qT_at = []
39	    for c in range(C.CHUNKS):
40	        w = m.stream.use(f"s_q{c}")
41	        done = dense.turned(m, c, lambda k, t: w[:, k, t * 128 : (t + 1) * 128], lambda k: L.hT[:, k, :], range(3), range(C.KT))
42	        m.stream.done(f"s_q{c}", done)
43	        m.act.wait(done, cols.ready)
44	        for t in range(3):
45	            src = m.psum.bank(c)[:, t * 128 : (t + 1) * 128]
46	            mark = m.act.mark(m.nc.scalar.activation(L.qT[:, c * 3 + t, :], src, ACT.Relu, bias=cols.col("sana_b_q", c * 3 + t), scale=1.0))
47	        m.bank_free(mark, c)
48	        L.qT_at.append(mark)
~~~

Should the memset run ahead of the qT reads, the failure could come from the race detector or from the check of the last writer of each byte. Where in lib/concourse are the messages of these two checks produced or described?

~~~text
$ grep -rnE 'potentially conflicting|RaceCondition|uninitialized' lib/concourse
(library or docs, not printed)
~~~

qkv.py:41-48 has act write qT under qT_at; those lines show no vector wait for it. The grep pointed to lib/concourse/race_detector.pyi:41-54 and 141 and lib/concourse/bass_interp_rust.pyi:453. Which lines there say whether the order check or the last-writer check comes first for one read?

~~~text
$ grep -rnE 'happens.before|vector clock|check_read|check_write|before the (read|access)|last writ|conflict' lib/concourse/race_detector.pyi
(nothing)
~~~

The grep of race_detector.pyi printed nothing. The last-writer check may live in the interpreter instead. Which lines of lib/concourse/bass_interp.py name the race detector's check of an access or the check of the tensor that last wrote a byte, and in which order?

~~~text
$ grep -rnE 'race_detector\.|check_race|last_writ|written through|conflicting|check_uninit' lib/concourse/bass_interp.py
(library or docs, not printed)
~~~

Neither grep showed which check comes first for one read. What orders the memset is the place of clear_old behind mix.shares in src/sana/layer.py:16-17, where vector has waited the four done marks. With the two lines exchanged, does the check fail on qT, and under which name?

The memset of hidT tile 11 for g=1 covers bytes 22208 to 22464 of the work region, inside qT at 21024 to 23328. The vector waits on done in mix.shares put it behind PE's qT reads. With clear_old ahead of mix.shares the vector engine can zero those bytes, likely while the state still travels, and PE's matmuls at mix.py:22 wait for state_at, qT_at and free banks. They should then read bytes last written through hidT, unordered with that write.

~~~diff
--- a/src/sana/layer.py
+++ b/src/sana/layer.py
@@ -13,8 +13,8 @@
     qkv.queries(m, L, cols)
     mix.total(m, L, got)
     meanwhile()
+    ffn.clear_old(m, L)
     mix.shares(m, L)
-    ffn.clear_old(m, L)
     project.project(m, L, rows)
     project.turned(m, L, cols)
     ffn.up(m, L, cols)
~~~

The build should succeed and the run should fail in section sana at the matmul reading qT: likely the read check, naming qT as potentially conflicting with hidT; failing that, a RaceCondition between the vector memset and that PE read.

~~~text
tile_stack_eva02_sana_gemma270.py: 42 modules, 1772 lines
E   concourse.bass_interp.WorkerRaceCondition: Worker process crashed during simulation: 1 (exit code 1), 2 (exit code 1), 3 (exit code 1), 4 (exit code 1), 5 (exit code 1), 6 (exit code 1), 7 (exit code 1), 8 (exit code 1)
E   Worker 1 raised bass_rust.RaceCondition: Single-core race (core 0)
E   READ(timed_kernel/s_qT_146) without proper synchronization with prior op WRITE(timed_kernel/s_hidT_147) which is DVE instruction #182, but this READ is only synchronized with DVE instructions through #178.
E   Prior Instruction I-3222 : DVE Memset out=[dt.uint32@timed_kernel/s_hidT_147_set+1472:[[1536, 96], [1, 64]]] mode=Const constant=0  update:S[dve_count]++1 layer=timed_kernel
E   Current Instruction I-3241 :  PE Matmult out=[dt.float32@banks_set+132:[[4096, 128], [1, 33]]] in=[dt.bfloat16@timed_kernel/s_state_153_set+132:[[304, 32], [1, 33]], dt.bfloat16@timed_kernel/s_qT_146_set+512:[[1152, 32], [1, 128]]] start_tensor_calc=True stop_tensor_calc=True tile_size=(32, 128) tile_position=(0, 0)  layer=timed_kernel
E   Prior WRITE AP: PhysicalAccessPattern(ap=[[1536, 96], [1, 64]], offset=1472, dtype=dt.uint32, dynamic_ap_info=None, memref='timed_kernel/s_hidT_147', memsetref='timed_kernel/s_hidT_147_set', shape_register=None, bass_ap=None)
E   Current READ AP: PhysicalAccessPattern(ap=[[1152, 32], [1, 128]], offset=512, dtype=dt.bfloat16, dynamic_ap_info=None, memref='timed_kernel/s_qT_146', memsetref='timed_kernel/s_qT_146_set', shape_register=None, bass_ap=None)
E   Shadow view of prior WRITE:1438
E   Shadow view of current READ:1491
E   Prior Instruction Traceback:
E     File "test_sim_stack_eva02_sana_gemma270.py", line 1161, in test_tile_stack_eva02_sana_gemma270
E       _rtest()
E     File "test_sim_stack_eva02_sana_gemma270.py", line 867, in test_tile_stack_eva02_sana_gemma270
E       _ret = tile_stack_eva02_sana_gemma270_kernel(tc, ins, outs)
E     File "src/main.py:13, in tile_stack_eva02_sana_gemma270_kernel
E       schedule__program(tc, ins, outs)
E     File "src/schedule.py:72, in schedule__program
E       sana_layer__run(m, S, scols, rows, while_state_travels)
E     File "src/sana/layer.py:16, in sana_layer__run
E       sana_ffn__clear_old(m, L)
E     File "src/sana/ffn.py:8, in sana_ffn__clear_old
E       m.dve.mark(m.nc.vector.memset(L.hidT[0 : sana_config__OLD, g, sana_config__HID_KT - 1, :], 0.0))
E   Current Instruction Traceback:
E     File "test_sim_stack_eva02_sana_gemma270.py", line 1161, in test_tile_stack_eva02_sana_gemma270
E       _rtest()
E     File "test_sim_stack_eva02_sana_gemma270.py", line 867, in test_tile_stack_eva02_sana_gemma270
E       _ret = tile_stack_eva02_sana_gemma270_kernel(tc, ins, outs)
E     File "src/main.py:13, in tile_stack_eva02_sana_gemma270_kernel
E       schedule__program(tc, ins, outs)
E     File "src/schedule.py:72, in schedule__program
E       sana_layer__run(m, S, scols, rows, while_state_travels)
E     File "src/sana/layer.py:17, in sana_layer__run
E       sana_mix__shares(m, L)
E     File "src/sana/mix.py:22, in sana_mix__shares
E       inst[j] = t.matmul(m.psum.bank(j)[:, at], L.qT[rows, g, :], L.state[rows, at], start=True, stop=True)
E   caused by RuntimeError: in instruction I-3241: OpDebugInfo(OpDebugInfoData { op_name: None, tensorizer_id: None, filename: Some("tile_stack_eva02_sana_gemma270.py"), lineno: Some(1537), bass_funcname: Some("sana_mix__shares"), kernel_name: Some("test_tile_stack_eva02_sana_gemma270:timed_kernel"), 
E   (The other workers' errors are in this exception's `raised`, and on stderr.)
1 failed
~~~

## Why

In src/sana/plan.py the shelf of hidT and the shelf of k, v and qT start at one mark, and clear_old's memset for g=1 lands in qT. In the passing version it follows mix.shares, where vector waits for all four PE done marks, set after the qT matmuls (mix.py:22-27). With clear_old ahead of mix.shares, the run ended in a RaceCondition between that memset and the qT read at mix.py:22. The runs do not isolate the change's other parts, such as zhT, use_all or the earlier sends.

In these runs, the versions passed where hidT's first write stood behind a wait on PE marks set after the qT reads, and the version with that write placed ahead of those reads, without such a wait, raced.

Read before the verdict: src/sana/plan.py:1-50, src/sana/mix.py:1-70, src/schedule.py:24-96, src/common/exchange.py:1-80, src/common/machine.py:1-80, src/common/stream.py:1-75, src/eva02/plan.py:1-62, src/eva02/ffn.py:1-80, src/common/consts.py:10-89, src/common/dense.py:1-50.
